# Will this change to a Trainium2 kernel pass its check?

The kernel runs 3 model parts in a row (whispd, granmoe, helium) on the 8 cores of one Trainium2 chip. It is written with Tile and Bass and kept as a source tree under src/, which a build step joins into one file. The check builds it, runs it in the instruction-level simulator with the race detector on, and compares the outputs with a reference. The source before the change passes.

## The change

~~~diff
--- a/src/common/stream.py
+++ b/src/common/stream.py
@@ -1,17 +1,21 @@
-RING = 8
+RING, TRICKLE = 8, 2
 class Load:
-    def __init__(self, name, dst, src, after=()):
-        self.name, self.dst, self.src, self.after = name, dst, src, after
+    def __init__(self, name, dst, src, after=(), trickle=False):
+        self.name, self.dst, self.src, self.after, self.trickle = name, dst, src, after, trickle
 def slot(k, i):
     return k.sem(f"stream.{i % RING}")
-def issue(k, loads, first):
-    for i, load in enumerate(loads, first):
+def complete(k, engine, i):
+    engine.wait_ge(slot(k, i), 16 * (i // RING + 1))
+def issue(k, loads):
+    for i, load in enumerate(loads):
         for name, count in load.after:
             k.sp.wait_ge(k.sem(name), count)
-        if i >= RING:
-            k.sp.wait_ge(slot(k, i), 16 * (i // RING))
+        ahead = i - (TRICKLE if load.trickle else RING)
+        if ahead >= 0:
+            complete(k, k.sp, ahead)
+        if load.trickle and i >= RING:
+            complete(k, k.sp, i - RING)
         k.sp.dma_start(out=load.dst, in_=load.src).then_inc(slot(k, i), 16)
 def need(k, engine, index, name):
-    i = index[name]
-    engine.wait_ge(slot(k, i), 16 * (i // RING + 1))
+    complete(k, engine, index[name])
 
--- a/src/granmoe/experts.py
+++ b/src/granmoe/experts.py
@@ -6,22 +6,24 @@
 from src.common.transpose import turn
 from src.granmoe import tokens
 from src.granmoe.config import EXPERTS
-BLOCK = (0, 0, 2, 2, 2, 2, 6, 6)
+from src.granmoe.loads import TRICKLE
+def block(e, matrix, slot):
+    return slot // 2 * 2 if (e, matrix) in TRICKLE else (0, 0, 2, 2, 2, 2, 6, 6)[slot]
 def products(k, e, slots, index):
     t, ring, order = k.t, e % 2, tokens.ORDER
-    begun = {BLOCK[slot] for slot in order[: order.index(slots[0])]}
+    seen = {(w, block(e, w, slot)) for w in ("wg", "wu") for slot in order[: order.index(slots[0])]}
     for slot in slots:
         if e == 0:
             tokens.ready(k, k.pe, slot)
         for w, bank, done, used in (("wg", 4, "moe.g", "moe.silu"), ("wu", 6, "moe.u", "moe.hid")):
             if slot == order[0] and e >= 2:
                 wait(k, k.pe, (used, e - 1))
-            if BLOCK[slot] not in begun:
-                need(k, k.pe, index, f"{w}{e}.{BLOCK[slot]}")
+            if (w, block(e, w, slot)) not in seen:
+                need(k, k.pe, index, f"{w}{e}.{block(e, w, slot)}")
+                seen.add((w, block(e, w, slot)))
             last = k.pe.matmul(k.ps[bank + ring][:, :], lhsT=t.h_m[:, slot, :], rhs=getattr(t, f"{w}{e}")[:, slot, :], start=slot == order[0], stop=slot == order[-1], skip_group_check=True)
             if slot == order[-1]:
                 last.then_inc(k.sem(done), 1)
-        begun.add(BLOCK[slot])
 def hidden(k, e):
     t, ring = k.t, e % 2
     wait(k, k.act, ("moe.g", e + 1), ("moe.hid", max(e - 1, 0)), ("moe.rs", 2))
--- a/src/granmoe/loads.py
+++ b/src/granmoe/loads.py
@@ -4,18 +4,18 @@
     gain = k.ins["granmoe_g_m"]
     rows = [(k.t.moe_gain_in[:, s : s + n], gain[f : f + 128 * n].rearrange("(p c) -> p c", c=n)) for s, f, n in BLOCKS]
     return rows + [(k.t.gates[:], k.ins["granmoe_gates"][:, :])]
-GATES = {
-    (2, "wu"): [("heads2", 32), ("heads2.left", 32)],
-    (3, "wu"): [("y0", 48)],
-}
+GATES = {(2, "wu"): [("heads2", 32), ("heads2.left", 32)]}
+TRICKLE = ((2, "wg"), (3, "wg"), (3, "wu"))
 def weights(k):
     out = []
     for e in range(EXPERTS):
         for short, name in (("wg", "gate"), ("wu", "up")):
-            src, dst = k.ins["granmoe_w_" + name], getattr(k.t, f"{short}{e}")
+            src, dst, trickle = k.ins["granmoe_w_" + name], getattr(k.t, f"{short}{e}"), (e, short) in TRICKLE
             for s, f, n in BLOCKS:
-                after = GATES.get((e, short), ()) if s == 0 else ()
-                out.append(Load(f"{short}{e}.{s}", dst[:, s : s + n, :], src[e, f : f + 128 * n, :].rearrange("(p c) n -> p c n", c=n), after))
-        out.append(Load(f"wd{e}", getattr(k.t, f"wd{e}")[:], k.ins["granmoe_w_down"][e].rearrange("(p c) n -> p c n", c=4), GATES.get((e, "wd"), ())))
-    return out
+                rows, step = src[e, f : f + 128 * n, :].rearrange("(p c) n -> p c n", c=n), 2 if trickle else n
+                for c in range(0, n, step):
+                    after = GATES.get((e, short), ()) if s + c == 0 else ()
+                    out.append(Load(f"{short}{e}.{s + c}", dst[:, s + c : s + c + step, :], rows[:, c : c + step, :], after, trickle))
+        out.append(Load(f"wd{e}", getattr(k.t, f"wd{e}")[:], k.ins["granmoe_w_down"][e].rearrange("(p c) n -> p c n", c=4)))
+    return out[:-1], out[-1:]
 
--- a/src/main.py
+++ b/src/main.py
@@ -15,11 +15,11 @@
     slab, banks = arena.slab(nc)
     with slab, banks as psum:
         k = Context(tc, ins, psum, shared.PLACES + whispd_plan.PLACES + granmoe_plan.PLACES + helium_plan.PLACES)
-        with tc.tile_critical(name="stack"):
+        with tc.tile_critical(name="stack", no_gpsimd_drain=True):
             schedule.emit(k)
         y0, y1, y2 = outs
-        nc.sync.dma_start(out=y0[0:128, :], in_=k.t.y0[:])
-        nc.sync.dma_start(out=y0[128:192, :], in_=k.t.y0_rest[:])
+        nc.sync.dma_start(out=y2[:, :], in_=k.t.y2[:].rearrange("b r c -> b (r c)"))
+        nc.scalar.dma_start(out=y0[0:128, :], in_=k.t.y0[:])
         nc.sync.dma_start(out=y1[:, :], in_=k.t.y1[:])
-        nc.sync.dma_start(out=y2[:, :], in_=k.t.y2[:].rearrange("b r c -> b (r c)"))
+        nc.scalar.dma_start(out=y0[128:192, :], in_=k.t.y0_rest[:])
 
--- a/src/schedule.py
+++ b/src/schedule.py
@@ -1,4 +1,5 @@
 from src.common import consts, exchange, stream, tables, vectors, warm
+from src.common.order import wait
 from src.granmoe import combine, experts
 from src.granmoe import loads as granmoe_loads
 from src.granmoe import tokens as granmoe_tokens
@@ -8,8 +9,8 @@
 from src.helium import tokens as helium_tokens
 from src.whispd import biases, cross_attn, cross_kv, cross_q, handover, loads, mlp, norms, out_proj, qkv, self_attn
 def emit(k):
-    experts_weights, (projections, rest) = granmoe_loads.weights(k), helium_loads.weights(k)
-    every = loads.weights(k) + experts_weights[:-1] + projections + experts_weights[-1:] + rest
+    (experts_weights, last_down), (projections, rest) = granmoe_loads.weights(k), helium_loads.weights(k)
+    every = loads.weights(k) + experts_weights + projections + last_down + rest
     index = {load.name: i for i, load in enumerate(every)}
     enter(k, every)
     whispd(k, index)
@@ -18,14 +19,12 @@
     settle(k)
 def enter(k, every):
     vectors.fetch(k, k.sp, "kv", loads.group(k, "kv"))
-    vectors.fetch(k, k.act, "qkv", loads.group(k, "qkv"))
-    vectors.fetch(k, k.act, "gain", loads.group(k, "gain"))
-    stream.issue(k, every, 0)
+    stream.issue(k, every)
     tables.logs(k)
     k.locate()
     consts.emit(k)
     exchange.meet(k)
-    for name in ("cross", "mlp"):
+    for name in ("gain", "qkv", "cross", "mlp"):
         vectors.fetch(k, k.pool, name, loads.group(k, name))
     vectors.fetch(k, k.pool, "granmoe", granmoe_loads.vectors(k))
     vectors.fetch(k, k.pool, "helium", helium_loads.vectors(k))
@@ -33,9 +32,10 @@
     t = k.t
     k.pe.wait_ge(k.sem("consts.pool"), 1)
     warm.spin(k, 40)
-    norms.enter(k, index)
-    biases.emit(k)
-    qkv.seed(k)
+    wait(k, k.pe, ("vec.kv", 32), ("consts.dve", 2))
+    norms.statistics(k, index)
+    biases.emit(k, 0)
+    norms.enter(k)
     cross_kv.turned(k, 0, index)
     cross_kv.lifted(k, 0)
     for i in range(cross_kv.OWN):
@@ -46,6 +46,10 @@
         cross_kv.copies(k, i)
         if i == 0:
             norms.turn_in(k)
+        if i == 2:
+            k.pe.wait_ge(k.sem("vec.qkv"), 48)
+            qkv.seed(k)
+            biases.emit(k, 1)
         if i in (3, 5):
             cross_kv.piece(k, i // 4)
     qkv.emit(k, index)
@@ -62,7 +66,7 @@
     norms.other_gains(k)
     cross_q.seed(k)
     warm.spin(k, 24)
-    out_proj.project(k, "heads", index, "wo", t.mix_all)
+    out_proj.project(k, "heads", index, "wo", 2, t.mix_all)
     norms.before_cross(k, meanwhile=lambda: warm.spin(k, 30))
     cross_q.emit(k, index)
     out_proj.seed_bias(k)
@@ -72,7 +76,7 @@
     mlp.seed(k)
     warm.spin(k, 30, bank=3)
     consts.emit_folds(k)
-    out_proj.project(k, "heads2", index, "wco", t.mix_all2)
+    out_proj.project(k, "heads2", index, "wco", 6, t.mix_all2)
     norms.before_mlp(k, meanwhile=lambda: warm.spin(k, 30, bank=3))
     tables.gelu(k)
     mlp.up(k, index)
--- a/src/whispd/biases.py
+++ b/src/whispd/biases.py
@@ -2,23 +2,17 @@
 from src.common.matmul import row
 from src.common.order import wait
 from src.whispd.config import B_CK, B_CV, B_K, B_V, E
-def emit(k):
-    t, ps, ones = k.t, k.ps, k.t.ones
-    wait(k, k.pe, ("vec.kv", 32), ("vec.qkv", 48), ("consts.dve", 2))
-    for n, first in enumerate((B_CK, B_K)):
-        for h in range(3):
-            at = E if h == 1 else 0
-            last = row(k.pe, ps[6][at : at + E, 3 * n + h : 3 * n + h + 1], t.rows[0:1, first + h * E : first + h * E + E], ones[0:1, 0:1], opens=n == 0 and h < 2)
-    last.then_inc(k.sem("bias.pe"), 1)
-    for n, first in enumerate((B_CV, B_V)):
-        last = row(k.pe, ps[5][:, 192 * n : 192 * n + 192], ones[0:1, 0:128], t.rows[0:1, first : first + 192], opens=n == 0)
-    last.then_inc(k.sem("bias.pe"), 1)
-    wait(k, k.dve, ("bias.pe", 1))
-    by_column = ps[6][:, 0:6].rearrange("p (n h) -> p n h", n=2)
-    k.dve.tensor_copy(out=t.k_bias[0:E, :, 0:3:2], in_=by_column[0:E, :, 0:3:2]).then_inc(k.sem("bias.dve"), 1)
-    k.dve.tensor_copy(out=t.k_bias[E : 2 * E, :, 1], in_=by_column[E : 2 * E, :, 1]).then_inc(k.sem("bias.dve"), 1)
-    wait(k, k.dve, ("bias.pe", 2))
-    k.dve.tensor_copy(out=t.v_bias[:], in_=ps[5][:, 0:384].rearrange("p (n c) -> p n c", n=2)).then_inc(k.sem("bias.dve"), 1)
+def emit(k, n):
+    t, bank, ones = k.t, k.ps[5 + n], k.t.ones
+    first_k, first_v = ((B_CK, B_CV), (B_K, B_V))[n]
+    for h in range(3):
+        at = E if h == 1 else 0
+        row(k.pe, bank[at : at + E, 192 + h : 193 + h], t.rows[0:1, first_k + h * E : first_k + h * E + E], ones[0:1, 0:1], opens=h < 2)
+    row(k.pe, bank[:, 0:192], ones[0:1, 0:128], t.rows[0:1, first_v : first_v + 192], opens=True).then_inc(k.sem("bias.pe"), 1)
+    wait(k, k.dve, ("bias.pe", n + 1))
+    k.dve.tensor_copy(out=t.k_bias[0:E, n, 0:3:2], in_=bank[0:E, 192:195:2]).then_inc(k.sem("bias.dve"), 1)
+    k.dve.tensor_copy(out=t.k_bias[E : 2 * E, n, 1:2], in_=bank[E : 2 * E, 193:194]).then_inc(k.sem("bias.dve"), 1)
+    k.dve.tensor_copy(out=t.v_bias[:, n, :], in_=bank[:, 0:192]).then_inc(k.sem("bias.dve"), 1)
 def keys_out(k, out, bank, n, width, sem):
     t, dve = k.t, k.dve
     both = bank[0:E, 0 : 2 * width].rearrange("e (h r) -> e h r", h=2)
--- a/src/whispd/loads.py
+++ b/src/whispd/loads.py
@@ -17,9 +17,9 @@
 }
 def group(k, name):
     return [vector(k, v) for v in GROUPS[name]]
-def _rows(k, dst, name, pieces=1, after=()):
+def _rows(k, dst, name, pieces=1, after=(), trickle=False):
     w, src, n = getattr(k.t, dst), k.ins["whispd_" + name].rearrange("(p c) n -> p c n", c=6), 6 // pieces
-    return [Load(f"{dst}.{i}", w[:, n * i : n * i + n, :], src[:, n * i : n * i + n, :], after if i == 0 else ()) for i in range(pieces)]
+    return [Load(f"{dst}.{i}", w[:, n * i : n * i + n, :], src[:, n * i : n * i + n, :], after if i == 0 else (), trickle) for i in range(pieces)]
 def weights(k):
     mem = k.ins["whispd_mem"].rearrange("(i p) d -> p i d", p=128)
     down = k.ins["whispd_w_down"].rearrange("(m p) n -> p m n", p=128)
@@ -36,8 +36,8 @@
         *_rows(k, "wv", "w_v"),
         *_rows(k, "wo", "w_o", 2),
         *_rows(k, "wcq", "w_cq"),
-        *_rows(k, "wco", "w_co", 2),
-        *_rows(k, "wup", "w_up", 2),
+        *_rows(k, "wco", "w_co", 6, trickle=True),
+        *_rows(k, "wup", "w_up", 6, trickle=True),
         *[Load(f"wdown.{i}", k.t.wdown[:, 3 * i : 3 * i + 3, :], down[:, 3 * i : 3 * i + 3, :], heads if i == 0 else ()) for i in range(2)],
     ]
 
--- a/src/whispd/mlp.py
+++ b/src/whispd/mlp.py
@@ -16,7 +16,7 @@
     return k.ps[4 + m // 3][:, m % 3 * 96 : m % 3 * 96 + 96]
 def up(k, index):
     t = k.t
-    for i in range(2):
+    for i in (4, 5):
         need(k, k.pe, index, f"wup.{i}")
     for m in range(6):
         for c in ORDER:
--- a/src/whispd/norms.py
+++ b/src/whispd/norms.py
@@ -5,12 +5,14 @@
 from src.whispd.out_proj import residual
 def _of(k, first):
     return k.t.gains[:, first : first + 6]
-def enter(k, index):
+def _tiles(k):
+    return [[(k.t.x[:, i, lo : lo + 384], lo, []) for lo in (0, 384)] for i in range(2)]
+def statistics(k, index):
+    need(k, k.dve, index, "x")
+    prenorm.statistics(k, "ln_a", _tiles(k))
+def enter(k):
     t = k.t
-    need(k, k.dve, index, "x")
-    tiles = [[(t.x[:, i, lo : lo + 384], lo, []) for lo in (0, 384)] for i in range(2)]
-    prenorm.statistics(k, "ln_a", tiles)
-    prenorm.normalize(k, "ln_a", tiles)
+    prenorm.normalize(k, "ln_a", _tiles(k))
     k.dve.wait_ge(k.sem("vec.gain"), 32)
     k.dve.tensor_copy(out=t.gains[:, 0:12], in_=t.gains_in[:, 0:12]).then_inc(k.sem("gains.dve"), 1)
     k.dve.wait_ge(k.sem("gains.dve"), 1)
--- a/src/whispd/out_proj.py
+++ b/src/whispd/out_proj.py
@@ -20,10 +20,10 @@
 def gather(k, name, src, out, after):
     wait(k, k.pool, after)
     exchange.within_half(k, name, lambda g, member: (out[32 * g : 32 * g + 32].rearrange("p j q -> p (j q)"), src[:]))
-def project(k, name, index, weights, mixed):
+def project(k, name, index, weights, pieces, mixed):
     w = getattr(k.t, weights)
-    for i in range(2):
-        need(k, k.pe, index, f"{weights}.{i}")
+    need(k, k.pe, index, f"{weights}.{pieces - 2}")
+    need(k, k.pe, index, f"{weights}.{pieces - 1}")
     exchange.landed(k, k.pe, name, 32)
     for bank, lo, hi in HALVES:
         chain(k.pe, k.ps[bank][0:ROWS, 0 : hi - lo], [(mixed[:, j, :], w[:, j, lo:hi]) for j in range(6)]).then_inc(k.sem(name + ".pe"), 1)
--- a/src/whispd/qkv.py
+++ b/src/whispd/qkv.py
@@ -31,7 +31,7 @@
     both = ps[4][0:E, 0:384].rearrange("e (h q) -> e h q", h=2)
     k.act.copy(out=t.queries[0:E, 0:3:2, :], in_=both[:, :, mine]).then_inc(act, 1)
     k.act.copy(out=t.queries[0:E, 1, :], in_=ps[4][E : 2 * E, mine]).then_inc(act, 1)
-    k.dve.wait_ge(k.sem("qkv.pe"), 2)
+    wait(k, k.dve, ("qkv.pe", 2), ("bias.dve", 6))
     biases.keys_out(k, t.keys[0:E], ps[2], 1, 192, dve)
     k.dve.wait_ge(k.sem("qkv.pe"), 3)
     by_head = lambda ap, j: ap.rearrange("r (j h e) -> r j h e", j=j, h=3)
~~~

## Review

In what order does src/schedule.py emit work to the engines, so that the moved fetches, qkv.seed and biases.emit can be placed?

~~~text
$ cat -n src/schedule.py | sed -n '1,80p'
1	from src.common import consts, exchange, stream, tables, vectors, warm
2	from src.granmoe import combine, experts
3	from src.granmoe import loads as granmoe_loads
4	from src.granmoe import tokens as granmoe_tokens
5	from src.helium import attend, cache, fold, output
6	from src.helium import loads as helium_loads
7	from src.helium import qkv as helium_qkv
8	from src.helium import tokens as helium_tokens
9	from src.whispd import biases, cross_attn, cross_kv, cross_q, handover, loads, mlp, norms, out_proj, qkv, self_attn
10	def emit(k):
11	    experts_weights, (projections, rest) = granmoe_loads.weights(k), helium_loads.weights(k)
12	    every = loads.weights(k) + experts_weights[:-1] + projections + experts_weights[-1:] + rest
13	    index = {load.name: i for i, load in enumerate(every)}
14	    enter(k, every)
15	    whispd(k, index)
16	    granmoe(k, index)
17	    helium(k, index)
18	    settle(k)
19	def enter(k, every):
20	    vectors.fetch(k, k.sp, "kv", loads.group(k, "kv"))
21	    vectors.fetch(k, k.act, "qkv", loads.group(k, "qkv"))
22	    vectors.fetch(k, k.act, "gain", loads.group(k, "gain"))
23	    stream.issue(k, every, 0)
24	    tables.logs(k)
25	    k.locate()
26	    consts.emit(k)
27	    exchange.meet(k)
28	    for name in ("cross", "mlp"):
29	        vectors.fetch(k, k.pool, name, loads.group(k, name))
30	    vectors.fetch(k, k.pool, "granmoe", granmoe_loads.vectors(k))
31	    vectors.fetch(k, k.pool, "helium", helium_loads.vectors(k))
32	def whispd(k, index):
33	    t = k.t
34	    k.pe.wait_ge(k.sem("consts.pool"), 1)
35	    warm.spin(k, 40)
36	    norms.enter(k, index)
37	    biases.emit(k)
38	    qkv.seed(k)
39	    cross_kv.turned(k, 0, index)
40	    cross_kv.lifted(k, 0)
41	    for i in range(cross_kv.OWN):
42	        if i + 1 < cross_kv.OWN:
43	            cross_kv.turned(k, i + 1, index)
44	            cross_kv.lifted(k, i + 1)
45	        cross_kv.products(k, i, index)
46	        cross_kv.copies(k, i)
47	        if i == 0:
48	            norms.turn_in(k)
49	        if i in (3, 5):
50	            cross_kv.piece(k, i // 4)
51	    qkv.emit(k, index)
52	    self_attn.scores(k)
53	    warm.spin(k, 6)
54	    self_attn.maxima(k)
55	    self_attn.shift(k)
56	    warm.spin(k, 8)
57	    self_attn.mix(k)
58	    warm.spin(k, 8)
59	    self_attn.turned(k)
60	    out_proj.gather(k, "heads", t.mix_t, t.mix_all, ("self.dve", 5))
61	    out_proj.seed_x(k, index)
62	    norms.other_gains(k)
63	    cross_q.seed(k)
64	    warm.spin(k, 24)
65	    out_proj.project(k, "heads", index, "wo", t.mix_all)
66	    norms.before_cross(k, meanwhile=lambda: warm.spin(k, 30))
67	    cross_q.emit(k, index)
68	    out_proj.seed_bias(k)
69	    cross_attn.emit(k)
70	    cross_attn.finish(k)
71	    out_proj.gather(k, "heads2", t.mix_t2, t.mix_all2, ("cross.mix_t", 1))
72	    mlp.seed(k)
73	    warm.spin(k, 30, bank=3)
74	    consts.emit_folds(k)
75	    out_proj.project(k, "heads2", index, "wco", t.mix_all2)
76	    norms.before_mlp(k, meanwhile=lambda: warm.spin(k, 30, bank=3))
77	    tables.gelu(k)
78	    mlp.up(k, index)
79	    mlp.quarter(k)
80	    tables.logs(k)
~~~

The diff shows biases.emit split into two banks, 5 and 6. Which banks and semaphores does the loop of src/whispd/cross_kv.py use between the two halves?

~~~text
$ cat -n src/whispd/cross_kv.py | sed -n '1,44p'
1	from src.common import exchange
2	from src.common.kinds import ADD
3	from src.common.matmul import chain
4	from src.common.order import wait
5	from src.common.stream import need
6	from src.common.transpose import turn
7	from src.whispd import biases
8	from src.whispd.config import E, HEADS
9	from src.whispd.qkv import pair_and_third
10	OWN = 6
11	PIECES = ((0, 4), (4, 6))
12	def turned(k, i, index):
13	    t = k.t
14	    need(k, k.pe, index, f"mem.{(0, 1, 1, 3, 3, 3)[i]}")
15	    wait(k, k.pe, ("kv.mem_t", i))
16	    turn(k.pe, [(k.pb[7][:, c * 128 : c * 128 + 128], t.mem[:, i, c:768:6]) for c in range(6)], t.ident).then_inc(k.sem("kv.turned"), 1)
17	def lifted(k, i):
18	    t = k.t
19	    wait(k, k.act, ("kv.turned", i + 1), ("kv.pe", max(i - 1, 0)))
20	    k.act.copy(out=t.mem_t[:, i % 2], in_=k.pb[7][:, 0:768].rearrange("p (c r) -> p c r", c=6)).then_inc(k.sem("kv.mem_t"), 1)
21	def products(k, i, index):
22	    t, ps, mem_t = k.t, k.ps[5 + i % 2], k.t.mem_t[:, i % 2]
23	    if i == 0:
24	        need(k, k.pe, index, "wck.0")
25	        need(k, k.pe, index, "wcv.0")
26	        wait(k, k.pe, ("bias.dve", 3))
27	    wait(k, k.pe, ("kv.out", max(3 * i - 3, 0)), ("kv.mem_t", i + 1))
28	    for n, (out, cols) in enumerate(pair_and_third(ps, 128)):
29	        chain(k.pe, out, [(t.wck[:, c, cols], mem_t[:, c, :]) for c in range(6)], opens=n == 0)
30	    chain(k.pe, ps[:, 256:448], [(mem_t[:, c, :], t.wcv[:, c, :]) for c in range(6)]).then_inc(k.sem("kv.pe"), 1)
31	def copies(k, i):
32	    t, ps, out = k.t, k.ps[5 + i % 2], k.sem("kv.out")
33	    wait(k, k.dve, ("kv.pe", i + 1))
34	    biases.keys_out(k, t.keys_c[0:E, i], ps, 0, 128, out)
35	    by_head = lambda ap: ap.rearrange("r (h e) -> r h e", h=HEADS)
36	    k.dve.tensor_tensor(out=t.values_c[:, i, :, 0:E], in0=by_head(ps[:, 256:448]), in1=by_head(t.v_bias[:, 0, :]), op=ADD).then_inc(out, 1)
37	def piece(k, n):
38	    t, (lo, hi) = k.t, PIECES[n]
39	    wait(k, k.pool, ("kv.out", 3 * hi))
40	    flat = lambda ap: ap.rearrange("p i h e -> p (i h e)")
41	    exchange.across_halves(k, f"kv.in{n}", [
42	        (flat(t.keys_c[0:E, OWN + lo : OWN + hi]), flat(t.keys_c[0:E, lo:hi])),
43	        (flat(t.values_c[:, OWN + lo : OWN + hi]), flat(t.values_c[:, lo:hi])),
44	    ])
~~~

The diff moves qkv.seed into the loop at block 2. Which bank does qkv.seed open, and what does src/whispd/qkv.py wait for before it reads the biases?

~~~text
$ cat -n src/whispd/qkv.py | sed -n '1,39p'
1	from src.common.kinds import ADD, ds
2	from src.common.matmul import chain, row
3	from src.common.order import wait
4	from src.common.stream import need
5	from src.whispd import biases
6	from src.whispd.config import B_Q, E, ROWS
7	def pair_and_third(bank, n):
8	    return ((bank[:, 0:n], slice(0, 2 * E)), (bank[0:E, n : 2 * n], slice(2 * E, 3 * E)))
9	def seed(k):
10	    wait(k, k.pe, ("vec.qkv", 48), ("consts.dve", 2))
11	    for i, (out, cols) in enumerate(pair_and_third(k.ps[4], 192)):
12	        row(k.pe, out, k.t.rows[0:1, B_Q + cols.start : B_Q + cols.stop], k.t.ones[0:1, 0:192], opens=i == 0)
13	def emit(k, index):
14	    t, ps, pe = k.t, k.ps, k.pe
15	    done = k.sem("qkv.pe")
16	    wait(k, pe, ("ln_a.lo", 3), ("ln_a.hi", 3))
17	    for bank, name in ((4, "wq"), (2, "wk")):
18	        need(k, pe, index, name + ".0")
19	        for i, (out, cols) in enumerate(pair_and_third(ps[bank], 192)):
20	            last = chain(pe, out, [(getattr(t, name)[:, c, cols], t.h_t[:, c, :]) for c in range(6)], opens=bank == 2 and i == 0)
21	        last.then_inc(done, 1)
22	    need(k, pe, index, "wv.0")
23	    for j in range(2):
24	        last = chain(pe, ps[3][0:ROWS, j * 192 : j * 192 + 192], [(t.h_t[:, c, j * 96 : j * 96 + 96], t.wv[:, c, :]) for c in range(6)], opens=j == 0)
25	    last.then_inc(done, 1)
26	    copies(k)
27	def copies(k):
28	    t, ps, act, dve = k.t, k.ps, k.sem("qkv.act"), k.sem("qkv.dve")
29	    k.act.wait_ge(k.sem("qkv.pe"), 1)
30	    mine = ds(k.at.act_rows, 96)
31	    both = ps[4][0:E, 0:384].rearrange("e (h q) -> e h q", h=2)
32	    k.act.copy(out=t.queries[0:E, 0:3:2, :], in_=both[:, :, mine]).then_inc(act, 1)
33	    k.act.copy(out=t.queries[0:E, 1, :], in_=ps[4][E : 2 * E, mine]).then_inc(act, 1)
34	    k.dve.wait_ge(k.sem("qkv.pe"), 2)
35	    biases.keys_out(k, t.keys[0:E], ps[2], 1, 192, dve)
36	    k.dve.wait_ge(k.sem("qkv.pe"), 3)
37	    by_head = lambda ap, j: ap.rearrange("r (j h e) -> r j h e", j=j, h=3)
38	    wide = by_head(t.v_bias[0:ROWS, 1, :], 1).broadcast_to([ROWS, 2, 3, E])
39	    k.dve.tensor_tensor(out=t.values[:, :, :, 0:E], in0=by_head(ps[3][0:ROWS, 0:384], 2), in1=wide, op=ADD).then_inc(dve, 1)
~~~

The diff replaces biases.emit and keeps the rest. How does keys_out in src/whispd/biases.py read k_bias?

~~~text
$ cat -n src/whispd/biases.py | sed -n '1,27p'
1	from src.common.kinds import ADD
2	from src.common.matmul import row
3	from src.common.order import wait
4	from src.whispd.config import B_CK, B_CV, B_K, B_V, E
5	def emit(k):
6	    t, ps, ones = k.t, k.ps, k.t.ones
7	    wait(k, k.pe, ("vec.kv", 32), ("vec.qkv", 48), ("consts.dve", 2))
8	    for n, first in enumerate((B_CK, B_K)):
9	        for h in range(3):
10	            at = E if h == 1 else 0
11	            last = row(k.pe, ps[6][at : at + E, 3 * n + h : 3 * n + h + 1], t.rows[0:1, first + h * E : first + h * E + E], ones[0:1, 0:1], opens=n == 0 and h < 2)
12	    last.then_inc(k.sem("bias.pe"), 1)
13	    for n, first in enumerate((B_CV, B_V)):
14	        last = row(k.pe, ps[5][:, 192 * n : 192 * n + 192], ones[0:1, 0:128], t.rows[0:1, first : first + 192], opens=n == 0)
15	    last.then_inc(k.sem("bias.pe"), 1)
16	    wait(k, k.dve, ("bias.pe", 1))
17	    by_column = ps[6][:, 0:6].rearrange("p (n h) -> p n h", n=2)
18	    k.dve.tensor_copy(out=t.k_bias[0:E, :, 0:3:2], in_=by_column[0:E, :, 0:3:2]).then_inc(k.sem("bias.dve"), 1)
19	    k.dve.tensor_copy(out=t.k_bias[E : 2 * E, :, 1], in_=by_column[E : 2 * E, :, 1]).then_inc(k.sem("bias.dve"), 1)
20	    wait(k, k.dve, ("bias.pe", 2))
21	    k.dve.tensor_copy(out=t.v_bias[:], in_=ps[5][:, 0:384].rearrange("p (n c) -> p n c", n=2)).then_inc(k.sem("bias.dve"), 1)
22	def keys_out(k, out, bank, n, width, sem):
23	    t, dve = k.t, k.dve
24	    both = bank[0:E, 0 : 2 * width].rearrange("e (h r) -> e h r", h=2)
25	    wide = t.k_bias[0:E, n, 0:3:2].rearrange("e (h o) -> e h o", o=1).broadcast_to([E, 2, width])
26	    dve.tensor_tensor(out=out[:, 0:3:2, :], in0=both, in1=wide, op=ADD).then_inc(sem, 1)
27	    dve.tensor_scalar(out=out[:, 1, :], in0=bank[E : 2 * E, 0:width], scalar1=t.k_bias[E : 2 * E, n, 1:2], scalar2=None, op0=ADD).then_inc(sem, 1)
~~~

The lines showed copies(1) on DVE reading bank 6, products(2) on PE waiting for kv.out 3, and emit(k, 1) placed behind it. Other open hazards: the dropped y0 gate, trickled loads, moved fetches, missing drain, output queues. Which byte ranges do the regions of src/common/arena.py cover?

~~~text
$ cat -n src/common/arena.py | sed -n '1,35p'
1	import math
2	from types import SimpleNamespace
3	from concourse import mybir
4	from src.common.kinds import BF16, F32, width
5	FIRST, END = 16512, 229344
6	REGIONS = {}
7	_at = 0
8	for _name, _size in (("stream", 61440), ("experts", 98304), ("consts", 12800), ("state", 40288)):
9	    REGIONS[_name] = (_at, _size)
10	    _at += _size
11	assert FIRST + _at <= END, FIRST + _at
12	def lay(region, start, rows):
13	    out, at = [], start
14	    for name, shape, dtype in rows:
15	        size = math.prod(shape[1:]) * width(dtype)
16	        out.append((name, shape, dtype, region, at))
17	        at += -(-size // 32) * 32
18	    assert at <= REGIONS[region][1], (region, start, at)
19	    return out, at
20	def place(nc, placings):
21	    t = SimpleNamespace()
22	    for name, shape, dtype, region, at in placings:
23	        tensor = nc.alloc_sbuf_tensor_at(name, list(shape), dtype, offset=FIRST + REGIONS[region][0] + at)
24	        setattr(t, name, tensor)
25	    return t
26	def banks(psum):
27	    wide = psum[:, :].bitcast(BF16)
28	    f32 = [psum[:, 512 * b : 512 * (b + 1)] for b in range(8)]
29	    b16 = [wide[:, 1024 * b : 1024 * (b + 1)] for b in range(8)]
30	    return f32, b16
31	def slab(nc):
32	    return (
33	        nc.sbuf_tensor("slab", [128, END - FIRST], mybir.dt.uint8),
34	        nc.psum_tensor("banks", [128, 8 * 512], F32),
35	    )
~~~

emit(k, 1) writes bank 6 through row. Does row or chain in src/common/matmul.py carry a wait of its own, and what does opens do?

~~~text
$ cat -n src/common/matmul.py | sed -n '1,9p'
1	def chain(pe, out, pairs, opens=False):
2	    last = None
3	    for i, (lhs_t, rhs) in enumerate(pairs):
4	        last = pe.matmul(out, lhsT=lhs_t, rhs=rhs, start=opens and i == 0, stop=i == len(pairs) - 1, skip_group_check=True)
5	    return last
6	def row(pe, out, ones, bias, opens=False):
7	    return chain(pe, out, [(ones, bias)], opens)
8	def split(width, piece=512):
9	    return [(a, min(width, a + piece)) for a in range(0, width, piece)]
~~~

Nothing has shown yet how the checker treats two engines on one PSUM bank. Which pages of docs/ describe the race detector?

~~~text
$ grep -rnE 'race detector|data race|happens.before|no_gpsimd_drain|race_detect' docs
(library or docs, not printed)
~~~

Bank 6 is written and read around block 2. Which places in src/ name kv.out, kv.pe, kv.mem_t or kv.turned?

~~~text
$ grep -rnE 'kv\.(out|pe|mem_t|turned)|kv\.in|"y0"' src
src/schedule.py:39:    cross_kv.turned(k, 0, index)
src/schedule.py:43:            cross_kv.turned(k, i + 1, index)
src/schedule.py:117:    sent = {"meet": 16, "heads": 32, "kv.in0": 16, "kv.in1": 16, "heads2": 32, "slices": 32, "x2_in": 16, "x2": 16, "y1_in": 16, "mix_h": 16, "y1": 8}
src/schedule.py:119:    exchange.left_by_some(k, "y0", 64, handover.READERS)
src/whispd/cross_attn.py:15:        wait(k, k.pe, ("cq.act", 2), ("kv.out", 18))
src/whispd/cross_attn.py:17:        exchange.landed(k, k.pe, f"kv.in{r - 1}", 16)
src/whispd/cross_attn.py:38:    wait(k, k.pe, ("cross.exp", u - 1) if u >= 2 else ("kv.mem_t", 6))
src/whispd/cross_kv.py:15:    wait(k, k.pe, ("kv.mem_t", i))
src/whispd/cross_kv.py:16:    turn(k.pe, [(k.pb[7][:, c * 128 : c * 128 + 128], t.mem[:, i, c:768:6]) for c in range(6)], t.ident).then_inc(k.sem("kv.turned"), 1)
src/whispd/cross_kv.py:19:    wait(k, k.act, ("kv.turned", i + 1), ("kv.pe", max(i - 1, 0)))
src/whispd/cross_kv.py:20:    k.act.copy(out=t.mem_t[:, i % 2], in_=k.pb[7][:, 0:768].rearrange("p (c r) -> p c r", c=6)).then_inc(k.sem("kv.mem_t"), 1)
src/whispd/cross_kv.py:27:    wait(k, k.pe, ("kv.out", max(3 * i - 3, 0)), ("kv.mem_t", i + 1))
src/whispd/cross_kv.py:30:    chain(k.pe, ps[:, 256:448], [(mem_t[:, c, :], t.wcv[:, c, :]) for c in range(6)]).then_inc(k.sem("kv.pe"), 1)
src/whispd/cross_kv.py:32:    t, ps, out = k.t, k.ps[5 + i % 2], k.sem("kv.out")
src/whispd/cross_kv.py:33:    wait(k, k.dve, ("kv.pe", i + 1))
src/whispd/cross_kv.py:39:    wait(k, k.pool, ("kv.out", 3 * hi))
src/whispd/cross_kv.py:41:    exchange.across_halves(k, f"kv.in{n}", [
src/whispd/handover.py:30:    exchange.to_all(k, "y0", _cut(k, t.y0, 0, READ))
src/whispd/mlp.py:28:    exchange.left(k, k.act, ("kv.in0", 16), ("kv.in1", 16))
src/whispd/plan.py:49:    ("y0", [128, 768], BF16),
src/whispd/qkv.py:15:    done = k.sem("qkv.pe")
src/whispd/qkv.py:29:    k.act.wait_ge(k.sem("qkv.pe"), 1)
src/whispd/qkv.py:34:    k.dve.wait_ge(k.sem("qkv.pe"), 2)
src/whispd/qkv.py:36:    k.dve.wait_ge(k.sem("qkv.pe"), 3)
src/granmoe/tokens.py:16:    exchange.landed(k, k.pe, "y0", 48)
src/granmoe/tokens.py:46:    exchange.landed(k, k.pool, "y0", 48)
src/granmoe/loads.py:9:    (3, "wu"): [("y0", 48)],
~~~

kv.out is waited for by PE in cross_kv.py line 27 and cross_attn.py line 15, and matmul.py adds no wait. The docs grep pointed to docs/trainium-docs/memories/02-psum.md at lines 189 and 206 for two engines on one PSUM bank. What counts there as ordered access, and at which granularity?

~~~text
$ cat -n docs/trainium-docs/memories/02-psum.md | sed -n '176,212p'
(library or docs, not printed)
~~~

The page said unordered accesses of two engines to one bank and quadrant are reported whatever their bytes. arena.py gave stream 61440, experts 98304, consts 12800 and state 40288 bytes as separate regions. Does any lay call in src/ place something else in the experts region under wu3, whose y0 gate is removed?

~~~text
$ grep -rnE 'lay\("|moe\.turned|heads2\.left|def settle' src
src/schedule.py:115:def settle(k):
src/common/plan.py:3:PLACES, END = lay("consts", 0, [
src/whispd/plan.py:4:STREAM, _ = lay("stream", 0, [
src/whispd/plan.py:17:CONSTS, CONSTS_END = lay("consts", shared.END, [
src/whispd/plan.py:24:STATE, STATE_END = lay("state", 0, [
src/whispd/plan.py:52:OVER_X, _ = lay("state", AT["x"], [("probs_c", [128, 3, 12, 96], BF16)])
src/whispd/plan.py:53:OVER_PROBS, _ = lay("state", AT["x"], [("quarter_x", [96, 768], F32)])
src/whispd/plan.py:54:OVER_KEYS, _ = lay("state", AT["keys_c"], [
src/whispd/plan.py:58:OWN, OVER_END = lay("state", AT["keys_c"] + 7680, [("own", [24, 768], BF16)])
src/whispd/plan.py:61:OVER_MEM, _ = lay("state", AT["mem_t"] + 1536, [("y0_rest", [64, 768], BF16)])
src/granmoe/tokens.py:22:        turn(k.pe, blocks, t.ident).then_inc(k.sem("moe.turned"), 1)
src/granmoe/tokens.py:23:    wait(k, k.dve, ("moe.turned", 1), ("moe.gain", 1))
src/granmoe/tokens.py:27:    wait(k, k.act, ("moe.turned", 2), ("moe.gain", 1))
src/granmoe/plan.py:4:EXPERTS, _ = lay("experts", 0, [(f"{n}{e}", [128, 4, 1024] if n == "wd" else [128, 8, 512], BF16) for e in range(4) for n in ("wg", "wu", "wd")])
src/granmoe/plan.py:5:CONSTS, CONSTS_END = lay("consts", before.CONSTS_END, [
src/granmoe/plan.py:14:LOW, LOW_END = lay("state", 0, [
src/granmoe/plan.py:22:HIGH, HIGH_END = lay("state", before.AT["keys_c"], [
src/granmoe/plan.py:28:FAR, FAR_END = lay("state", before.AT["values_c"], [
src/granmoe/loads.py:8:    (2, "wu"): [("heads2", 32), ("heads2.left", 32)],
src/helium/plan.py:5:STREAM, _ = lay("stream", 0, [
src/helium/plan.py:21:CONSTS, _ = lay("consts", before.CONSTS_END, [
src/helium/plan.py:30:LOW, LOW_END = lay("state", before.LOW_END, [
src/helium/plan.py:43:FAR, _ = lay("state", whispd.STATE_END, [("second", [128, 2, 512], BF16)])
src/helium/loads.py:2:READ = (("moe.turned", 2),)
~~~

The four plan files place the expert tiles alone in their region, so wu3 without y0 shares no bytes. Could src/common/consts.py block the gain and qkv fetches now behind it on Pool?

~~~text
$ cat -n src/common/consts.py | sed -n '1,31p'
1	from src.common.kinds import ADD, FREE, GE, NE
2	from src.common.order import wait
3	HIDDEN = -float(2**100)
4	def emit(k):
5	    t, pool, dve = k.t, k.pool, k.dve
6	    p, d = k.sem("consts.pool"), k.sem("consts.dve")
7	    dve.memset(t.ident[:], 0.0)
8	    dve.memset(t.mask[:, 0:192], 0.0)
9	    dve.memset(t.mask[:, 192:288], HIDDEN)
10	    dve.memset(t.mask_t[:, 0:2, :], 0.0)
11	    dve.memset(t.mask_t[:, 2, :], HIDDEN).then_inc(d, 1)
12	    dve.memset(t.ones_col[:], 1.0)
13	    dve.memset(t.quarter[:], 0.25)
14	    dve.memset(t.ones[:], 1.0).then_inc(d, 1)
15	    dve.memset(t.values[:, :, :, 64], 1.0)
16	    dve.memset(t.values_c[:, 0:6, :, 64], 1.0).then_inc(d, 1)
17	    wait(k, pool, ("consts.dve", 1))
18	    for step, (out, op, sign, n) in enumerate(((t.ident[:], NE, 1, 128), (t.mask[:, 96:192], GE, 1, 96), (t.mask_t[:, 1, :], GE, -1, 96))):
19	        wait(k, pool, ("consts.pool", step))
20	        fill = 1.0 if op == NE else HIDDEN
21	        pool.affine_select(out=out, in_=out, compare_op=op, fill=fill, base=0, pattern=[[-sign, n]], channel_multiplier=sign).then_inc(p, 1)
22	    for step, out in enumerate((t.keys[64:65], t.keys_c[64:65]), 3):
23	        wait(k, pool, ("consts.pool", step))
24	        pool.memset(out, 1.0).then_inc(p, 1)
25	def emit_folds(k):
26	    t, dve, d = k.t, k.dve, k.sem("consts.dve")
27	    with k.nc.allow_low_precision(reason="sums of one 1 and zeros"):
28	        for out, rows, n in ((t.fold24, 96, 24), (t.fold16, 128, 16), (t.fold3, 24, 3)):
29	            copies = t.ident[0:rows, 0:rows].rearrange("r (c i) -> r i c", i=n)
30	            dve.tensor_reduce(out=out[:], in_=copies, axis=FREE, op=ADD).then_inc(d, 1)
31	        dve.tensor_tensor(out=t.batch[:], in0=t.ident[0:64, 0:24], in1=t.ident[0:64, 32:56], op=ADD).then_inc(d, 1)
~~~

The diff rewrites the head of src/granmoe/experts.py, whose block names must match the trickled load names. How are slots handed to products, and do each expert's names and waits line up?

~~~text
$ cat -n src/granmoe/experts.py | sed -n '1,59p'
1	from src.common import exchange
2	from src.common.kinds import FN, MUL
3	from src.common.matmul import chain
4	from src.common.order import wait
5	from src.common.stream import need
6	from src.common.transpose import turn
7	from src.granmoe import tokens
8	from src.granmoe.config import EXPERTS
9	BLOCK = (0, 0, 2, 2, 2, 2, 6, 6)
10	def products(k, e, slots, index):
11	    t, ring, order = k.t, e % 2, tokens.ORDER
12	    begun = {BLOCK[slot] for slot in order[: order.index(slots[0])]}
13	    for slot in slots:
14	        if e == 0:
15	            tokens.ready(k, k.pe, slot)
16	        for w, bank, done, used in (("wg", 4, "moe.g", "moe.silu"), ("wu", 6, "moe.u", "moe.hid")):
17	            if slot == order[0] and e >= 2:
18	                wait(k, k.pe, (used, e - 1))
19	            if BLOCK[slot] not in begun:
20	                need(k, k.pe, index, f"{w}{e}.{BLOCK[slot]}")
21	            last = k.pe.matmul(k.ps[bank + ring][:, :], lhsT=t.h_m[:, slot, :], rhs=getattr(t, f"{w}{e}")[:, slot, :], start=slot == order[0], stop=slot == order[-1], skip_group_check=True)
22	            if slot == order[-1]:
23	                last.then_inc(k.sem(done), 1)
24	        begun.add(BLOCK[slot])
25	def hidden(k, e):
26	    t, ring = k.t, e % 2
27	    wait(k, k.act, ("moe.g", e + 1), ("moe.hid", max(e - 1, 0)), ("moe.rs", 2))
28	    k.act.activation(out=t.silu[:, ring, :], in_=k.ps[4 + ring][:, :], func=FN.Silu, scale=t.moe_rstd[:, 0:1]).then_inc(k.sem("moe.silu"), 1)
29	    wait(k, k.dve, ("moe.u", e + 1), ("moe.silu", e + 1), ("moe.t", max(e - 1, 0)), ("moe.gated", 1))
30	    k.dve.scalar_tensor_tensor(out=t.hidden[:, ring, :], in0=k.ps[6 + ring][:, :], scalar=t.gated[:, e : e + 1], in1=t.silu[:, ring, :], op0=MUL, op1=MUL).then_inc(k.sem("moe.hid"), 1)
31	def turned(k, e):
32	    t, ring = k.t, e % 2
33	    wait(k, k.pe, ("moe.hid", e + 1), ("moe.hid_t", max(e - 1, 0)))
34	    turn(k.pe, [(k.pb[2 + ring][:, 128 * c : 128 * c + 128], t.hidden[:, ring, c:512:4]) for c in range(4)], t.ident).then_inc(k.sem("moe.t"), 1)
35	    wait(k, k.dve, ("moe.t", e + 1))
36	    if e == 0:
37	        exchange.left(k, k.dve, ("slices", 32), ("heads", 32), ("heads2", 32))
38	    k.dve.tensor_copy(out=t.hidden_t[:, ring], in_=k.pb[2 + ring][:, 0:512].rearrange("f (c t) -> f c t", c=4)).then_inc(k.sem("moe.hid_t"), 1)
39	def down(k, e, index):
40	    t = k.t
41	    need(k, k.pe, index, f"wd{e}")
42	    wait(k, k.pe, ("moe.hid_t", e + 1))
43	    for n in (0, 1):
44	        last = chain(k.pe, k.ps[n][:, :], [(t.hidden_t[:, e % 2, c, :], getattr(t, f"wd{e}")[:, c, 512 * n : 512 * n + 512]) for c in range(4)], opens=e == 0)
45	        if e == EXPERTS - 1:
46	            last.then_inc(k.sem("moe.y"), 1)
47	def emit(k, index, between):
48	    order = tokens.ORDER
49	    products(k, 0, order, index)
50	    hidden(k, 0)
51	    for e in range(1, EXPERTS):
52	        products(k, e, order[:5], index)
53	        turned(k, e - 1)
54	        products(k, e, order[5:], index)
55	        hidden(k, e)
56	        between(e)
57	        down(k, e - 1, index)
58	    turned(k, EXPERTS - 1)
59	    down(k, EXPERTS - 1, index)
~~~

Pool meets waits on consts.dve and consts.pool in consts.py, set ahead of the vectors, and the expert block names match the new pieces. Bank 6 decides, since no printed wait holds PE there for copies(1). Does the check report a data race?

## Verdict

1. The change splits biases.emit: n=0 uses bank 5 before the loop, n=1 uses bank 5+1=6 inside the cross_kv loop after copies(2).
2. Before, both halves preceded products(0), which waits bias.dve 3 (cross_kv.py line 26), so PE overwrote neither bias bank early.
3. Now PE runs products(2) on bank 5 with kv.out 3*2-3=3, which copies(0) alone meets, then qkv.seed (vec.qkv, consts.dve), then rows into bank 6. copies(1) reads bank 6 on DVE and brings kv.out from 3 to 6. PE waits kv.out 6 first in products(3), behind these rows. lifted on ACT waits kv.turned and kv.pe, not kv.out. Nothing orders the rows behind copies(1).
4. After them products(3) overwrites bank 6, waiting kv.out 6 and kv.mem_t 4, while DVE reads the new biases after copies(2), at kv.out 9. bias.dve 6 is waited for on DVE, not by PE there. This is a second unordered pair.
5. 02-psum.md says unordered accesses of two engines to one bank and quadrant are reported.
6. Closed: wu3 without the y0 gate lies in its own region (arena.py line 8); need on wup.4 and wup.5 covers the earlier pieces, as piece i waits for i-2; block names match; consts.py does not block Pool.
7. Open: the missing Pool drain and the output queues. They weigh less than bank 6.

Forecast: data race.

## The check

~~~text
tile_stack_whispd_granmoe_helium.py: 46 modules, 1502 lines
E   concourse.bass_interp.WorkerRaceCondition: Worker process crashed during simulation: 1 (exit code 1), 2 (exit code 1), 3 (exit code 1), 4 (exit code 1), 5 (exit code 1), 6 (exit code 1), 7 (exit code 1), 8 (exit code 1)
E   Worker 1 raised bass_rust.PsumBankConflict: PSUM bank conflict (core 0): PE WRITE(banks) and the earlier DVE READ(banks) both use PSUM bank 6, partitions 0-31, and nothing orders them: the earlier instruction is DVE instruction #33 and engine PE is only synchronized with DVE instructions through #27. Two engines may not access one 2048-byte PSUM bank within the same 32-partition quadrant at the same time, reads included and whether or not their bytes overlap (here partitions 0-127 on DVE and 0-63 on PE): the bank is one single-ported RAM per partition and the hardware does not arbitrate. On trn2 the NEFF runs to completion and NRT reports TRAINIUM_NC_ERROR_TYPE_PSUM_COLLISION (NRT_EXEC_COMPLETED_WITH_ERR, code 1004), a colliding read can return corrupted data and a colliding Activation or DVE write is mostly dropped; measured for every pairing of a PE write, an Activation read or write and a DVE read or write in one block, clean across quadrants and across banks. Order the two with a semaphore wait, or put them on different banks. (neuron-cc's scheduler fences such pairs, in a pa
E   Prior Instruction I-620 : DVE TensorTensor out=[dt.bfloat16@timed_kernel/values_c_139_set+195:[[2340, 128], [65, 3], [1, 64]]] in=[dt.float32@banks_set+3328:[[4096, 128], [1, 192]], dt.bfloat16@timed_kernel/v_bias_119_set:[[384, 128], [1, 192]]] op=AluOpType.add  update:S[kv.out]++1 layer=timed_kernel
E   Current Instruction I-661 :  PE Matmult out=[dt.float32@banks_set+3264:[[4096, 64], [1, 1]]] in=[dt.bfloat16@timed_kernel/ones_95_set:[[192, 1], [1, 1]], dt.bfloat16@timed_kernel/rows_115_set+192:[[4224, 1], [1, 64]]] start_tensor_calc=True stop_tensor_calc=True tile_size=(32, 64) tile_position=(0, 0)  layer=timed_kernel
E   Prior READ AP: PhysicalAccessPattern(ap=[[4096, 128], [1, 192]], offset=3328, dtype=dt.float32, dynamic_ap_info=None, memref='banks', memsetref='banks_set', shape_register=None, bass_ap=None)
E   Current WRITE AP: PhysicalAccessPattern(ap=[[4096, 64], [1, 1]], offset=3264, dtype=dt.float32, dynamic_ap_info=None, memref='banks', memsetref='banks_set', shape_register=None, bass_ap=None)
E   Prior Instruction Traceback:
E     File "test_sim_stack_whispd_granmoe_helium.py", line 1161, in test_tile_stack_whispd_granmoe_helium
E       _rtest()
E     File "test_sim_stack_whispd_granmoe_helium.py", line 867, in test_tile_stack_whispd_granmoe_helium
E       _ret = tile_stack_whispd_granmoe_helium_kernel(tc, ins, outs)
E     File "src/main.py:19, in tile_stack_whispd_granmoe_helium_kernel
E       schedule__emit(k)
E     File "src/schedule.py:16, in schedule__emit
E       schedule__whispd(k, index)
E     File "src/schedule.py:46, in schedule__whispd
E       whispd_cross_kv__copies(k, i)
E     File "src/whispd/cross_kv.py:36, in whispd_cross_kv__copies
E       k.dve.tensor_tensor(out=t.values_c[:, i, :, 0:whispd_config__E], in0=by_head(ps[:, 256:448]), in1=by_head(t.v_bias[:, 0, :]), op=common_kinds__ADD).then_inc(out, 1)
E   Current Instruction Traceback:
E     File "test_sim_stack_whispd_granmoe_helium.py", line 1161, in test_tile_stack_whispd_granmoe_helium
E       _rtest()
E     File "test_sim_stack_whispd_granmoe_helium.py", line 867, in test_tile_stack_whispd_granmoe_helium
E       _ret = tile_stack_whispd_granmoe_helium_kernel(tc, ins, outs)
E     File "src/main.py:19, in tile_stack_whispd_granmoe_helium_kernel
E       schedule__emit(k)
E     File "src/schedule.py:16, in schedule__emit
E       schedule__whispd(k, index)
E     File "src/schedule.py:52, in schedule__whispd
E       whispd_biases__emit(k, 1)
E     File "src/whispd/biases.py:10, in whispd_biases__emit
E       common_matmul__row(k.pe, bank[at : at + whispd_config__E, 192 + h : 193 + h], t.rows[0:1, first_k + h * whispd_config__E : first_k + h * whispd_config__E + whispd_config__E], ones[0:1, 0:1], opens=h < 2)
E     File "src/common/matmul.py:7, in common_matmul__row
E       return common_matmul__chain(pe, out, [(ones, bias)], opens)
E     File "src/common/matmul.py:4, in common_matmul__chain
E       last = pe.matmul(out, lhsT=lhs_t, rhs=rhs, start=opens and i == 0, stop=i == len(pairs) - 1, skip_group_check=True)
E   (The other workers' errors are in this exception's `raised`, and on stderr.)
1 failed
~~~

## Finding the cause

The check reports a PSUM bank conflict on bank 6, between copies(1) on DVE and the first row of biases.emit(k, 1) on PE. The open question is whether a PE wait on kv.out 6 and one on bias.dve 6 clear both pairs and leave nothing behind them.

The message names bank 6: PE Matmult I-661 from biases.py line 10 under schedule.py line 52, against DVE TensorTensor I-620 from cross_kv.py line 36, with PE synchronized with DVE through #27 and the read being #33. The change put biases.emit(k, 1) behind copies(2) and on bank 5+1=6. PE's last kv.out wait is then 3*2-3=3, from products(2), while copies(1), reading bank 6, raises kv.out from 3 to 6. PE waits kv.out 6 only in products(3), behind the rows. The reverse pair also lacks order: products(3) writes bank 6 with a wait on kv.out 6, while DVE reads the new biases after copies(2), which ends at kv.out 9; bias.dve 6 is waited for on DVE, not on PE there.

~~~diff
--- a/src/whispd/biases.py
+++ b/src/whispd/biases.py
@@ -5,6 +5,7 @@
 def emit(k, n):
     t, bank, ones = k.t, k.ps[5 + n], k.t.ones
     first_k, first_v = ((B_CK, B_CV), (B_K, B_V))[n]
+    wait(k, k.pe, ("kv.out", 6 * n))
     for h in range(3):
         at = E if h == 1 else 0
         row(k.pe, bank[at : at + E, 192 + h : 193 + h], t.rows[0:1, first_k + h * E : first_k + h * E + E], ones[0:1, 0:1], opens=h < 2)
--- a/src/whispd/cross_kv.py
+++ b/src/whispd/cross_kv.py
@@ -24,6 +24,8 @@
         need(k, k.pe, index, "wck.0")
         need(k, k.pe, index, "wcv.0")
         wait(k, k.pe, ("bias.dve", 3))
+    if i == 3:
+        wait(k, k.pe, ("bias.dve", 6))
     wait(k, k.pe, ("kv.out", max(3 * i - 3, 0)), ("kv.mem_t", i + 1))
     for n, (out, cols) in enumerate(pair_and_third(ps, 128)):
         chain(k.pe, out, [(t.wck[:, c, cols], mem_t[:, c, :]) for c in range(6)], opens=n == 0)
~~~

The bank 6 conflict goes in both directions, and no cycle forms: copies(1) needs kv.pe 2, issued before the rows, and bias.dve 6 needs bias.pe 2 and copies(2), both ahead of products(3). The kernel likely passes; the missing Pool drain stays the least certain part.

~~~text
tile_stack_whispd_granmoe_helium.py: 46 modules, 1505 lines
Relative error of output 0 in the simulator: 4.667e-03
Relative error of output 1 in the simulator: 5.049e-03
Relative error of output 2 in the simulator: 6.017e-03
1 passed
~~~

The fix was run again with one part left out at a time (lines of the changed kernel):
- src/whispd/biases.py:8: needed; without it: E   concourse.bass_interp.WorkerRaceCondition: Worker process crashed during simulation: 1 (exit code 1), 2 (exit code 1), 3 (exit code 1), 4 (exit code 1), 5 (exit code 1), 6 (exit code 1), 7 (exit c
- src/whispd/cross_kv.py:27: needed; without it: E   concourse.bass_interp.WorkerRaceCondition: Worker process crashed during simulation: 1 (exit code 1), 2 (exit code 1), 3 (exit code 1), 4 (exit code 1), 5 (exit code 1), 6 (exit code 1), 7 (exit c

## Why

The change moved the second half of the biases behind copies(2) in src/schedule.py and put its rows on bank 6. PE's latest kv.out wait was then 3, in products(2), which copies(0) alone meets; copies(1), whose DVE instructions read bank 6 and raise kv.out to 6, was not awaited by PE before the rows. The check reported PsumBankConflict on bank 6 between DVE line 36 of cross_kv.py and PE line 10 of biases.py. With PE waits for kv.out 6 before the rows and bias.dve 6 before products(3), the kernel passed. Leaving out either brought a WorkerRaceCondition, whose printed text ends before naming the accesses, so the bias.dve pair rests on the source lines.

In these runs the check passed where PE waited for the counts raised by DVE's earlier reads of bank 6 before writing it, and failed where one such wait was missing.

Read before the verdict: src/schedule.py:1-80, src/whispd/cross_kv.py:1-44, src/whispd/qkv.py:1-39, src/whispd/biases.py:1-27, src/common/arena.py:1-35, src/common/matmul.py:1-9, docs/trainium-docs/memories/02-psum.md:176-212, src/common/consts.py:1-31, src/granmoe/experts.py:1-59.
